# Will this change to a Trainium2 kernel pass its check?

The kernel runs 3 model parts in a row (fastc, vitl, phimoe) on the 8 cores of one Trainium2 chip. It is written with Tile and Bass and kept as a source tree under src/, which a build step joins into one file. The check builds it, runs it in the instruction-level simulator with the race detector on, and compares the outputs with a reference. The source before the change passes.

## The change

~~~diff
--- a/src/common/columns.py
+++ b/src/common/columns.py
@@ -8,7 +8,7 @@
         rows += spare
         assert rows <= 128
         self.name, self.vectors, self.n = name, vectors, rows
-        self.rows = m.arena.at(name + "_rows", [rows, 128], BF16, offset)
+        self.rows = m.arena.at(name + "_rows", [128, 128], BF16, offset)
         self.cols = m.arena.at(name + "_cols", [128, rows], F32, offset + 256)
     def load(self, m, done, queue, more=()):
         moves = [(self.rows[self.at[k] : self.at[k] + v.shape[0] // 128, :], v.rearrange("(k p) -> k p", p=128)) for k, v in self.vectors]
@@ -18,7 +18,7 @@
         done.more[(sem, 16 * (len(moves) + len(more)))] = [self.rows]
     def turn(self, m, bank, scaled=(), line=None):
         out = m.arena.bank16(bank)[:, 0 : self.n]
-        t = m.pe.did(m.nc.tensor.transpose(out, self.rows[:, :], m.const.ident[0 : self.n, 0 : self.n]))
+        t = m.pe.did(m.nc.tensor.transpose(out, self.rows[0 : self.n, :], m.const.ident[0 : self.n, 0 : self.n]))
         if line is m.act:
             m.act.wait(t)
             return m.act.did(m.nc.scalar.copy(out=self.cols[:, :], in_=out))
--- a/src/fastc/ffn.py
+++ b/src/fastc/ffn.py
@@ -6,8 +6,7 @@
 from src.fastc.config import GROUPS, HIDDEN, ROWS
 TILES = 6
 def add_bias(m, out, rows, r, n):
-    k = rows.shape[0]
-    return m.nc.tensor.matmul(out, lhsT=rows[:, :], rhs=m.const.ident[0:k, r : r + 1].to_broadcast([k, n]), start=False, stop=True)
+    return m.nc.tensor.matmul(out, lhsT=rows[:, :], rhs=m.const.ident[:, r : r + 1].to_broadcast([128, n]), start=False, stop=True)
 def up_group(m, f, g, up, columns, key, hT, banks):
     nc, pe, act, ticks = m.nc, m.pe, m.act, []
     for first in range(0, 16, TILES):
--- a/src/fastc/start.py
+++ b/src/fastc/start.py
@@ -39,8 +39,10 @@
 def start(m, f, stream):
     nc, pe, act, pool = m.nc, m.pe, m.act, m.pool
     with section(m, "zeros") as done:
-        m.dve.did(nc.vector.memset(f.rows[:, :, :], 0.0))
-        done.dve = [f.rows]
+        for t in (f.early.rows[:, :], f.late.rows[:, :], f.rows[:, :, :]):
+            m.dve.did(nc.vector.memset(t, 0.0))
+        done.at((m.dve, 1), f.early.rows)
+        done.dve = [f.rows, f.late.rows]
     with section(m, "first_loads") as done:
         load_first(m, f, done)
         load_rest(m, f, done, stream)
~~~

## Review

The change widens the rows tile of Columns to 128 partitions and adds two memsets. What do the lines of src/common/columns.py show about where rows and cols lie and which queue and semaphore load them?

~~~text
$ cat -n src/common/columns.py | sed -n '1,60p'
1	from src.common.names import BF16, F32
2	class Columns:
3	    def __init__(self, m, name, vectors, offset, spare=0):
4	        self.at, rows = {}, 0
5	        for key, v in vectors:
6	            self.at[key] = rows
7	            rows += v.shape[0] // 128
8	        rows += spare
9	        assert rows <= 128
10	        self.name, self.vectors, self.n = name, vectors, rows
11	        self.rows = m.arena.at(name + "_rows", [rows, 128], BF16, offset)
12	        self.cols = m.arena.at(name + "_cols", [128, rows], F32, offset + 256)
13	    def load(self, m, done, queue, more=()):
14	        moves = [(self.rows[self.at[k] : self.at[k] + v.shape[0] // 128, :], v.rearrange("(k p) -> k p", p=128)) for k, v in self.vectors]
15	        sem = m.tc.alloc_semaphore("in_" + self.name)
16	        for out, src in [*moves, *more]:
17	            queue.dma_start(out=out, in_=src).then_inc(sem, 16)
18	        done.more[(sem, 16 * (len(moves) + len(more)))] = [self.rows]
19	    def turn(self, m, bank, scaled=(), line=None):
20	        out = m.arena.bank16(bank)[:, 0 : self.n]
21	        t = m.pe.did(m.nc.tensor.transpose(out, self.rows[:, :], m.const.ident[0 : self.n, 0 : self.n]))
22	        if line is m.act:
23	            m.act.wait(t)
24	            return m.act.did(m.nc.scalar.copy(out=self.cols[:, :], in_=out))
25	        m.dve.wait(t)
26	        t = m.dve.did(m.nc.vector.tensor_copy(out=self.cols[:, :], in_=out))
27	        for key, k, n, factor in scaled:
28	            m.dve.wait(t)
29	            c = self.cols[:, self.at[key] + k : self.at[key] + k + n]
30	            t = m.dve.did(m.nc.vector.tensor_scalar(c, c, factor, None, m.alu.mult))
31	        return t
32	    def __call__(self, key, k=0):
33	        c = self.at[key] + k
34	        return self.cols[:, c : c + 1]
~~~

Lines 11 and 12 place rows at offset and cols 256 bytes later, and lines 13 to 18 load rows by DMA on a passed queue without any wait inside load. What do the lines of src/fastc/start.py show about what stands between the zeros section and the loads into early.rows and late.rows?

~~~text
$ cat -n src/fastc/start.py | sed -n '1,80p'
1	from src.common.engines import section
2	from src.common.names import ACT, ALU
3	from src.common.stream import hold
4	from src.common.warm import keep_warm
5	from src.fastc.config import EPS, GROUPS, HALO, OWN, ROWS, TAPS
6	def load_first(m, f, done):
7	    nc, x, edge = m.nc, m.ins["fastc_x"], m.tc.alloc_semaphore("in_edges")
8	    in_x = m.tc.alloc_semaphore("in_x")
9	    q, pid, p = nc.sync, m.pid, nc.scalar.partition_id()
10	    for queue, out, first, n in ((q, f.xin[HALO:ROWS, 0, :], pid * OWN, 80), (nc.scalar, f.xin[0:80, 1, :], p * OWN + 80, 80),
11	                                 (q, f.xin[0:HALO, 0, :], ((pid + 7) & 7) * OWN + (OWN - HALO), HALO), (nc.scalar, f.xin[80:ROWS, 1, :], ((p + 1) & 7) * OWN, HALO)):
12	        queue.dma_start(out=out, in_=x[m.ds(first, n), :]).then_inc(in_x, 16)
13	    f.early.load(m, done, nc.scalar)
14	    f.taps.load(m, done, nc.scalar)
15	    table = nc.inline_tensor(m.np.array([[r > 0, r < 7] for r in range(8)], dtype="float32"), name="fc_edges")
16	    q.dma_start(out=f.mask[:, :], in_=table[m.ds(pid, 1), :].to_broadcast([128, 2])).then_inc(edge, 16)
17	    done.more.update({(in_x, 64): [f.xin], (edge, 16): [f.mask]})
18	def load_rest(m, f, done, stream):
19	    q, i = m.nc.sync, m.ins
20	    in_rows, in_angles = (m.tc.alloc_semaphore("in_" + k) for k in ("rows", "angles"))
21	    stream.emit(done, 0, 1)
22	    for k in f.row_at:
23	        m.nc.scalar.dma_start(out=f.row_in(k), in_=i["fastc_" + k][0:512].unsqueeze(0)).then_inc(in_rows, 16)
24	    r = f.late.n - 8
25	    f.late.load(m, done, q, [(f.late.rows[r : r + 8, 64 * c : 64 * c + 64], i["fastc_b_" + k].rearrange("(h e) -> h e", e=64)) for c, k in enumerate("qk")])
26	    for j, k in enumerate(("fastc_cos", "fastc_sin")):
27	        q.dma_start(out=f.angles[:, j, :, :], in_=i[k].rearrange("(g p) n -> p g n", p=80)).then_inc(in_angles, 16)
28	    stream.emit(done, 2, 3)
29	    done.more.update({(in_rows, 16 * len(f.row_at)): [f.rows], (in_angles, 32): [f.angles]})
30	def load_small(m, f, v, h):
31	    with section(m, "load_small") as done:
32	        hold(m, (f.mix_got,))
33	        in_out, q = m.tc.alloc_semaphore("in_out_rows"), m.nc.sync
34	        for k, t in f.bc.items():
35	            q.dma_start(out=t[:, :], in_=m.ins["fastc_" + k].unsqueeze(0).to_broadcast([ROWS, 512])).then_inc(in_out, 16)
36	        done.more[(in_out, 32)] = [*f.bc.values(), f.mix_got]
37	        v.load(m, done)
38	        h.load(m, done)
39	def start(m, f, stream):
40	    nc, pe, act, pool = m.nc, m.pe, m.act, m.pool
41	    with section(m, "zeros") as done:
42	        m.dve.did(nc.vector.memset(f.rows[:, :, :], 0.0))
43	        done.dve = [f.rows]
44	    with section(m, "first_loads") as done:
45	        load_first(m, f, done)
46	        load_rest(m, f, done, stream)
47	    with section(m, "constants") as done:
48	        f.norm.clear(m)
49	        m.const.make(m)
50	        done.pool = [*m.const.all(), f.norm.mv]
51	    with section(m, "first_norm") as done:
52	        keep_warm(m, 11)
53	        pe.did(nc.tensor.matmul(m.arena.bank(0)[:, 0:128], lhsT=m.const.ident[:, :], rhs=m.const.ident[:, :], start=True, stop=True))
54	        act.did(nc.scalar.activation(out=f.rinv[:, 0:1], in_=m.const.half[0:ROWS, 0:1], func=ACT.Silu))
55	        for g, t in enumerate(f.norm.norm_both(m, [lambda g=g: (f.xin[:, g, :], None) for g in range(GROUPS)], EPS)):
56	            done.at(t, f.norm.xn[g])
57	        done.pe = [m.const.ident, m.const.pick, m.arena.pairs[0]]
58	        done.act = [m.const.half, f.rinv]
59	        done.dve = [f.xin, *f.norm.own()]
60	        done.pool = [m.const.half, f.norm.mv, f.norm.rstd]
61	class Meanwhile:
62	    def __init__(self, m, f):
63	        self.m, self.f = m, f
64	    def before(self):
65	        m, f = self.m, self.f
66	        ticks = [c.turn(m, bank, scaled) for c, bank, scaled in ((f.early, 5, ()), (f.taps, 4, (("taps", 0, 36, 0.5),)))]
67	        m.act.wait(ticks[0])
68	        m.dve.wait(ticks[1])
69	    def emit(self):
70	        m, f, nc, dve = self.m, self.f, self.m.nc, self.m.dve
71	        for k in range(4):
72	            for j in range(TAPS):
73	                dve.did(nc.vector.tensor_scalar(f.diag[:, k, j, :], m.const.ident[:, :], f.taps("taps", 4 * j + k), None, ALU.mult))
74	        zero = [dve.did(nc.vector.memset(t, 0.0)) for t in (f.rot[:, :], f.qT[:, :], f.kT[:, :])][-1]
75	        dve.wait(zero)
76	        dve.did(nc.vector.memset(f.kT[64:65, :], 1.0))
77	        dve.did(nc.vector.memset(f.V[:, :, 64:65], 1.0))
78	        for a in (0, 64):
79	            dve.did(nc.vector.tensor_copy(out=f.rot[a : a + 32, a + 32 : a + 64], in_=m.const.ident[a : a + 32, a : a + 32]))
80	            dve.did(nc.vector.tensor_copy(out=f.rot[a + 32 : a + 64, a : a + 32], in_=m.const.minus[a + 32 : a + 64, a + 32 : a + 64]))
~~~

Lines 41 to 46 put the memset in section zeros and the loads in first_loads, with no explicit wait between; the change also passes a tuple of m.dve and 1 to done.at. What do the lines of src/common/engines.py show about section, done.at, done.dve, done.more and did?

~~~text
$ cat -n src/common/engines.py | sed -n '1,80p'
1	from contextlib import contextmanager
2	class Line:
3	    def __init__(self, sem, engine):
4	        self.engine, self.sem, self.n, self.seen = engine, sem, 0, {}
5	    def did(self, ins):
6	        ins.then_inc(self.sem, 1)
7	        self.n += 1
8	        return self, self.n
9	    def wait(self, *ticks):
10	        for tick in ticks:
11	            if tick is None:
12	                continue
13	            line, n = tick
14	            if self.seen.get(line, 0) < n:
15	                self.engine.wait_ge(line.sem, n)
16	                self.seen[line] = n
17	    def now(self):
18	        return self, self.n
19	class Done:
20	    def __init__(self):
21	        self.pe, self.act, self.dve, self.pool, self.more = [], [], [], [], {}
22	    def at(self, tick, *tensors):
23	        line, n = tick
24	        self.more.setdefault((line.sem, n), []).extend(tensors)
25	@contextmanager
26	def section(m, name):
27	    lines = {"pe": m.pe, "act": m.act, "dve": m.dve, "pool": m.pool}
28	    for line in lines.values():
29	        line.n, line.seen = 0, {}
30	    done, table = Done(), {}
31	    with m.tc.tile_critical(name=name, done=table):
32	        yield done
33	        for key, line in lines.items():
34	            tensors = getattr(done, key)
35	            assert line.n > 0 or not tensors, (name, key)
36	            if line.n:
37	                table.setdefault((line.sem, line.n), []).extend(whole(t) for t in tensors)
38	        for key, tensors in done.more.items():
39	            table.setdefault(key, []).extend(whole(t) for t in tensors)
40	def whole(t):
41	    return t[(slice(None),) * len(t.shape)]
42	class Banks:
43	    def __init__(self, m, banks):
44	        self.m, self.banks, self.turn, self.free = m, banks, 0, {}
45	    def take(self):
46	        b = self.banks[self.turn % len(self.banks)]
47	        self.turn += 1
48	        self.m.pe.wait(self.free.get(b))
49	        return b
50	    def give(self, b, tick):
51	        self.free[b] = tick
~~~

Lines 5 to 40 show that did counts per engine and restarts at each section, and that done.at adds a key of semaphore and count to the table of tile_critical. Hazards to weigh: unwritten partitions read, overlap of the larger tiles, a load that does not wait for the memset of its tile. Which lines of src/ build Columns, call add_bias, or use rows?

~~~text
$ grep -rnE 'Columns\(|add_bias|\.rows\b|Columns' src
src/vitl/state.py:1:from src.common.columns import Columns
src/vitl/state.py:12:        self.cols = Columns(m, "vl", [(k, i["vitl_" + k]) for k in keys], COLS)
src/vitl/fold.py:27:        done.pe += [v.cols.rows]
src/common/columns.py:2:class Columns:
src/common/columns.py:11:        self.rows = m.arena.at(name + "_rows", [rows, 128], BF16, offset)
src/common/columns.py:14:        moves = [(self.rows[self.at[k] : self.at[k] + v.shape[0] // 128, :], v.rearrange("(k p) -> k p", p=128)) for k, v in self.vectors]
src/common/columns.py:18:        done.more[(sem, 16 * (len(moves) + len(more)))] = [self.rows]
src/common/columns.py:21:        t = m.pe.did(m.nc.tensor.transpose(out, self.rows[:, :], m.const.ident[0 : self.n, 0 : self.n]))
src/common/norms.py:4:        self.rows, self.groups, self.width, self.p = rows, groups, width, slice(first, first + rows)
src/common/norms.py:46:        self.m, self.done, self.rows, self.p, self.free = m, done, rows, p or slice(0, rows), [None, None]
src/common/norms.py:52:                to = m.arena.bank16(6 + i)[:, j * self.rows : (j + 1) * self.rows]
src/common/norms.py:58:        return self.m.arena.bank16(6 + i)[:, 0 : half * self.rows].rearrange("p (k t) -> p k t", t=self.rows)
src/common/norms.py:60:        m, half, ticks, cols = self.m, tiles // 2, [], cols or slice(0, self.rows)
src/phimoe/state.py:1:from src.common.columns import Columns
src/phimoe/state.py:9:        self.cols = Columns(m, "ph", [(k, i["phimoe_" + k]) for k in ("g_a", "b_a")], COLS, spare=2)
src/phimoe/state.py:57:        self.cols.load(m, done, q, [(self.cols.rows[r + j : r + j + 1, c : c + 64], i[k]) for j, k in enumerate(("phimoe_cos", "phimoe_sin")) for c in (0, 64)])
src/phimoe/prepare.py:31:        done.pe = [h.keys, h.cols.rows, h.tiles16, m.const.ident, *m.arena.pairs[0:3]]
src/fastc/start.py:25:    f.late.load(m, done, q, [(f.late.rows[r : r + 8, 64 * c : 64 * c + 64], i["fastc_b_" + k].rearrange("(h e) -> h e", e=64)) for c, k in enumerate("qk")])
src/fastc/start.py:29:    done.more.update({(in_rows, 16 * len(f.row_at)): [f.rows], (in_angles, 32): [f.angles]})
src/fastc/start.py:42:        m.dve.did(nc.vector.memset(f.rows[:, :, :], 0.0))
src/fastc/start.py:43:        done.dve = [f.rows]
src/fastc/start.py:102:        done.pe += [f.taps.rows, f.late.rows, f.trig]
src/fastc/state.py:1:from src.common.columns import Columns
src/fastc/state.py:12:        self.early = Columns(m, "fc_early", [(k, v(k)) for k in KEYS_EARLY], COLS)
src/fastc/state.py:13:        self.late = Columns(m, "fc", [(k, v(k)) for k in KEYS], COLS + 384, spare=8)
src/fastc/state.py:14:        self.taps = Columns(m, "fc_taps", [("taps", v("taps").rearrange("j f -> (j f)"))], COLS + 1024)
src/fastc/state.py:15:        self.rows = at("fc_rows", [128, 2, 512], BF16, BROW)
src/fastc/state.py:63:        return self.rows[p : p + 1, c, :]
src/fastc/state.py:66:        return self.rows[:, c, :], p // 32
src/fastc/conv.py:7:from src.fastc.ffn import add_bias
src/fastc/conv.py:37:            last = add_bias(m, ps, f.late.rows, first + 4 * half + t, ROWS)
src/fastc/conv.py:85:        done.pe = [f.mix_got, m.const.ident, m.const.pick, f.rows, f.late.rows, f.hT, f.pw1, f.u, f.diag, f.pw2, *m.arena.pairs[0:3]]
src/fastc/ffn.py:8:def add_bias(m, out, rows, r, n):
src/fastc/ffn.py:20:            last = add_bias(m, ps, columns.rows, columns.at[key] + t, ROWS)
src/fastc/ffn.py:55:        done.pe += [up, *down, f.rows, columns.rows, m.const.ident, m.const.pick, f.hid, f.hT, m.arena.pairs[2]]
src/fastc/qkv.py:7:from src.fastc.ffn import add_bias
src/fastc/qkv.py:21:                last = add_bias(m, ps, f.late.rows, first + 4 * i + a, HALF)
src/fastc/qkv.py:44:        done.pe = [*s.xn, f.late.rows, m.const.ident, f.hT, f.wqk, f.rot, f.raw, *m.arena.pairs[0:2]]
src/fastc/qkv.py:58:        done.pe = [m.const.pick, f.rows, f.hT, f.wv, m.arena.pairs[2]]
~~~

Columns is built in five places: fastc early, late and taps, vitl cols and phimoe cols; add_bias is called in conv.py line 37, ffn.py line 20 and qkv.py line 21, on late.rows or columns.rows. The arena places early, late and taps. Which lines of src/ define the method at of the arena, bank16, or set early, late and taps?

~~~text
$ grep -rnE 'def at\(|def bank16|\.early\b|\.late\b|\.taps\b' src
src/common/arena.py:10:    def at(self, name, shape, dtype, offset):
src/common/arena.py:18:    def bank16(self, i):
src/common/engines.py:22:    def at(self, tick, *tensors):
src/fastc/start.py:13:    f.early.load(m, done, nc.scalar)
src/fastc/start.py:14:    f.taps.load(m, done, nc.scalar)
src/fastc/start.py:24:    r = f.late.n - 8
src/fastc/start.py:25:    f.late.load(m, done, q, [(f.late.rows[r : r + 8, 64 * c : 64 * c + 64], i["fastc_b_" + k].rearrange("(h e) -> h e", e=64)) for c, k in enumerate("qk")])
src/fastc/start.py:66:        ticks = [c.turn(m, bank, scaled) for c, bank, scaled in ((f.early, 5, ()), (f.taps, 4, (("taps", 0, 36, 0.5),)))]
src/fastc/start.py:73:                dve.did(nc.vector.tensor_scalar(f.diag[:, k, j, :], m.const.ident[:, :], f.taps("taps", 4 * j + k), None, ALU.mult))
src/fastc/start.py:91:        f.late.turn(m, 0, line=act)
src/fastc/start.py:102:        done.pe += [f.taps.rows, f.late.rows, f.trig]
src/fastc/start.py:103:        done.act += [f.trig, f.angles, f.wqk, f.wq, f.wk, f.late.cols, f.trigT, m.arena.pairs[0]]
src/fastc/start.py:104:        done.at(self.made, f.diag, f.taps.cols, m.const.ident, m.const.minus, f.rot, f.qT, f.kT, f.V)
src/fastc/state.py:12:        self.early = Columns(m, "fc_early", [(k, v(k)) for k in KEYS_EARLY], COLS)
src/fastc/state.py:13:        self.late = Columns(m, "fc", [(k, v(k)) for k in KEYS], COLS + 384, spare=8)
src/fastc/state.py:14:        self.taps = Columns(m, "fc_taps", [("taps", v("taps").rearrange("j f -> (j f)"))], COLS + 1024)
src/fastc/state.py:57:        return (self.early if key in KEYS_EARLY else self.late)(key, k)
src/fastc/state.py:59:        c = self.late.n - 8 + h
src/fastc/state.py:60:        return self.late.cols[:, c : c + 1]
src/fastc/conv.py:30:    (rows, at), first = f.row("b_pw1"), f.late.at["b_pw1"]
src/fastc/conv.py:37:            last = add_bias(m, ps, f.late.rows, first + 4 * half + t, ROWS)
src/fastc/conv.py:85:        done.pe = [f.mix_got, m.const.ident, m.const.pick, f.rows, f.late.rows, f.hT, f.pw1, f.u, f.diag, f.pw2, *m.arena.pairs[0:3]]
src/fastc/conv.py:86:        done.act = [f.hT, f.gate, f.late.cols, m.arena.pairs[0]]
src/fastc/conv.py:87:        done.dve = [f.x, *s.own(), *s.xn, f.hT, f.late.cols, f.gate, f.u, f.mask, m.arena.pairs[1]]
src/fastc/ffn.py:29:    rows, columns = 16 // len(down), f.early if tag == "f1" else f.late
src/fastc/qkv.py:11:    first = f.late.n - 8
src/fastc/qkv.py:21:                last = add_bias(m, ps, f.late.rows, first + 4 * i + a, HALF)
src/fastc/qkv.py:44:        done.pe = [*s.xn, f.late.rows, m.const.ident, f.hT, f.wqk, f.rot, f.raw, *m.arena.pairs[0:2]]
src/fastc/qkv.py:45:        done.act = [f.hT, f.raw, f.late.cols, m.arena.pairs[0]]
src/fastc/qkv.py:46:        done.dve = [f.hT, f.late.cols, f.trigT, f.raw, f.straight, f.turned, f.qk, m.arena.pairs[1]]
~~~

The grep pointed to src/common/arena.py lines 10 and 18 for at and bank16. What do these lines show about how a tile of a given shape and offset is placed?

~~~text
$ cat -n src/common/arena.py | sed -n '1,40p'
1	from src.common.names import BF16, F32
2	SLAB_BYTES = 212_000
3	BANK = 512
4	class Arena:
5	    def __init__(self, nc):
6	        self.nc = nc
7	        self.base = (nc.sbuf_base + 31) // 32 * 32
8	        self.slab = nc.alloc_sbuf_tensor("slab", [128, SLAB_BYTES // 4], F32)
9	        self.pairs = [nc.alloc_psum_tensor(f"banks{2 * i}{2 * i + 1}", [128, 2, BANK], F32) for i in range(4)]
10	    def at(self, name, shape, dtype, offset):
11	        size = 4 if dtype == F32 else 2
12	        for n in shape[1:]:
13	            size *= n
14	        assert offset % 32 == 0 and offset + size <= SLAB_BYTES, (name, offset, size)
15	        return self.nc.alloc_sbuf_tensor_at(name, shape, dtype, offset=self.base + offset)
16	    def bank(self, i):
17	        return self.pairs[i // 2][:, i % 2, :]
18	    def bank16(self, i):
19	        return self.bank(i).bitcast(BF16)
~~~

Early, late and taps all have tiles starting at partition 0, since arena line 15 passes no start partition. Which lines of docs describe tile_critical with done, and the count keys?

~~~text
$ grep -rnE 'done=|tile_critical' docs
(library or docs, not printed)
~~~

The grep in docs pointed to programming-models/02-tile.md, lines 118 to 160, for sections with done, where values count from the entry. What do these lines state about which engine waits for which tensor?

~~~text
$ cat -n docs/trainium-docs/programming-models/02-tile.md | sed -n '116,172p'
(library or docs, not printed)
~~~

The memsets and the loads are ordered: by 02-tile.md line 153, in a section with done Tile holds a body instruction back until earlier work on its own operands is through, and holds later code back, where it depends on what the body does with a tile in the list, until the value given for that tile is reached. The caller of up_group decides which rows tile the widened matmul reads. What do the lines of src/fastc/ffn.py show about add_bias and rows?

~~~text
$ cat -n src/fastc/ffn.py | sed -n '1,75p'
1	from src.common.consts import add_row
2	from src.common.engines import Banks, section
3	from src.common.names import ACT, ALU
4	from src.common.norms import Turner, in_turn
5	from src.common.warm import stay_warm
6	from src.fastc.config import GROUPS, HIDDEN, ROWS
7	TILES = 6
8	def add_bias(m, out, rows, r, n):
9	    k = rows.shape[0]
10	    return m.nc.tensor.matmul(out, lhsT=rows[:, :], rhs=m.const.ident[0:k, r : r + 1].to_broadcast([k, n]), start=False, stop=True)
11	def up_group(m, f, g, up, columns, key, hT, banks):
12	    nc, pe, act, ticks = m.nc, m.pe, m.act, []
13	    for first in range(0, 16, TILES):
14	        b, n = banks.take(), min(TILES, 16 - first)
15	        for t in range(first, first + n):
16	            ps = m.arena.bank(b)[:, (t - first) * ROWS : (t - first + 1) * ROWS]
17	            for i, k in enumerate(in_turn(4)):
18	                pe.wait(hT[k])
19	                nc.tensor.matmul(ps, lhsT=up[:, k, t * 128 : (t + 1) * 128], rhs=f.hT[:, g, k, :], start=i == 0, stop=False)
20	            last = add_bias(m, ps, columns.rows, columns.at[key] + t, ROWS)
21	        act.wait(pe.did(last))
22	        src, out = m.arena.bank(b)[:, 0 : n * ROWS], f.hid[:, g, first : first + n, :].rearrange("p k t -> p (k t)")
23	        t = act.did(nc.scalar.activation(out=out, in_=src, func=ACT.Silu))
24	        banks.give(b, t)
25	        ticks += [t] * n
26	    return ticks
27	def ffn(m, f, x, tag, up, down, meanwhile, tail, now=(0, 1)):
28	    nc, pe, act, s = m.nc, m.pe, m.act, f.norm
29	    rows, columns = 16 // len(down), f.early if tag == "f1" else f.late
30	    row, at = f.row("b_" + tag + "down")
31	    with section(m, "ffn_" + tag) as done:
32	        meanwhile.before()
33	        turner, banks, hid = Turner(m, done, ROWS), Banks(m, (0, 1, 2, 3)), []
34	        for g in range(GROUPS):
35	            turner.flip(lambda k: s.xn[g][0:ROWS, 128 * k : 128 * k + 128], 4)
36	            done.at(pe.now(), s.xn[g])
37	            hT = turner.scaled(f.hT[:, g, :, :], 4, lambda k: f.cols("g_" + tag, k), lambda k: f.cols("b_" + tag, k))
38	            if g == 0:
39	                meanwhile.emit()
40	            hid.append(up_group(m, f, g, up, columns, f"b_{tag}up", hT, banks))
41	        meanwhile.later(hid[1][0])
42	        for pair in m.arena.pairs[0:2]:
43	            done.at(pe.now(), pair)
44	            done.at(act.now(), pair)
45	        for g in range(GROUPS):
46	            ps = m.arena.bank(4 + g)[0:ROWS, :]
47	            add_row(m, ps, row, at, ROWS)
48	            for k in range(16):
49	                pe.wait(hid[g][k])
50	                last = nc.tensor.matmul(ps, lhsT=f.hid[:, g, k, :], rhs=down[k // rows][:, k % rows, :], start=False, stop=k == 15)
51	            made = pe.did(last)
52	            if g in now:
53	                join(m, f, done, x, g, made, tail)
54	        meanwhile.end()
55	        done.pe += [up, *down, f.rows, columns.rows, m.const.ident, m.const.pick, f.hid, f.hT, m.arena.pairs[2]]
56	        done.act += [columns.cols, f.hT, f.hid]
57	        done.dve += [f.x, *s.own(), f.hT, columns.cols] + [x] * (x is not f.x)
58	        done.pool += [s.rstd, s.mv, m.const.half]
59	        meanwhile.last(done)
60	def join(m, f, done, x, g, made, tail):
61	    m.dve.wait(made)
62	    t = m.dve.did(m.nc.vector.scalar_tensor_tensor(f.x[:, g, :], m.arena.bank(4 + g)[0:ROWS, :], 0.5, x[:, g, :], ALU.mult, ALU.add))
63	    done.at(t, m.arena.pairs[2])
64	    tail(done, g, t)
65	def then_norm(m, f, eps):
66	    def tail(done, g, tick):
67	        done.at(f.norm.norm(m, g, f.x[:, g, :], eps, tick), f.norm.xn[g])
68	    return tail
~~~

The constants decide the shape of ident, whose full partition range the changed add_bias reads. What do the lines of src/common/consts.py show about the shapes and who writes ident?

~~~text
$ cat -n src/common/consts.py | sed -n '1,40p'
1	from src.common.names import ALU, BF16, F32
2	WIDE = 168
3	class Consts:
4	    def __init__(self, m, offset):
5	        at = m.arena.at
6	        self.ident = at("ident", [128, 128], BF16, offset)
7	        self.minus = at("minus", [128, 128], BF16, offset + 256)
8	        self.pick = at("pick", [128, 4, WIDE], BF16, offset + 512)
9	        self.half = at("half", [128, 8], F32, offset + 512 + 8 * WIDE)
10	    def make(self, m):
11	        g, pool = m.nc.gpsimd, m.pool
12	        pool.wait(pool.did(g.memset(self.ident[:, :], 0.0)))
13	        first = pool.did(g.affine_select(out=self.ident[:, :], in_=self.ident[:, :], compare_op=ALU.not_equal, fill=1.0, base=0,
14	                                         pattern=[[-1, 128]], channel_multiplier=1))
15	        pool.did(g.memset(self.half[:, :], -0.5))
16	        pool.wait(pool.did(g.memset(self.pick[:, :, :], 0.0)))
17	        pool.did(g.affine_select(out=self.pick[:, :, :], in_=self.pick[:, :, :], compare_op=ALU.not_equal, fill=1.0, base=0,
18	                                 pattern=[[-32, 4], [0, WIDE]], channel_multiplier=1))
19	        pool.wait(first)
20	        pool.did(g.tensor_scalar(self.minus[:, :], self.ident[:, :], -1.0, None, ALU.mult))
21	    def all(self):
22	        return [self.ident, self.minus, self.pick, self.half]
23	def add_row(m, out, rows, j, n, first=True, last=False):
24	    return m.nc.tensor.matmul(out, lhsT=m.const.pick[:, j, 0:n], rhs=rows, start=first, stop=last)
~~~

Lines 12 to 14 of consts.py write ident fully. Does the changed kernel pass the check?

## Verdict

1. The change widens the rows tile of each Columns to 128 partitions, clears early.rows and late.rows, and lets add_bias contract over 128 partitions. Before, rows had n partitions, filled by DMA, and add_bias read those.
2. Unwritten reads: add_bias is called in ffn.py 20, conv.py 37 and qkv.py 21, on early.rows or late.rows, both cleared. taps, vl and ph rows are not cleared, but columns.py 21 then reads rows 0 to n. ident is fully written (consts.py 12 to 14). Zero rows add zero.
3. Memset against load: the zeros section lists early at DVE count 1, late and f.rows at 3. The body makes three increments, so both values are true. By 02-tile.md line 153 the DMAs of first_loads into these tiles wait for the listed counts, and the keys of the zeros section list the whole tiles.
4. Semaphore: the counts in done are taken from section entry.
5. Blocking: the memsets stand first on DVE in start; the loads into the cleared tiles wait for them, and no memset waits for a load in the lines printed, so no cycle is seen.
6. Overlap: arena.at starts tiles at partition 0 and size per partition is unchanged, so no new pair of tiles overlaps, though a pair that already overlapped may share more partitions.
7. The weightiest risk, the load passing its memset, is closed by step 3.

Forecast: passes.

## The check

~~~text
tile_stack_fastc_vitl_phimoe.py: 35 modules, 1498 lines
Relative error of output 0 in the simulator: 3.693e-03
Relative error of output 1 in the simulator: 4.536e-03
Relative error of output 2 in the simulator: 5.417e-03
1 passed
~~~

## What the pass rests on

The kernel passed, and no race was reported. The order of the memset and the loads of late.rows likely rests on the count under which that tile is listed. Which library lines describe RaceCondition?

~~~text
$ grep -rnE 'RaceCondition|race_detect|race detector' lib/concourse
(library or docs, not printed)
~~~

Which lines of docs describe the race detector?

~~~text
$ grep -rnE '[Rr]ace detect|RaceCondition|vector clock|happens-before' docs
(library or docs, not printed)
~~~

The library grep pointed to race_detector.pyi, lines 41 to 141, for RaceCondition. Do its comments show whether a wait for a low count orders later increments that were already made?

~~~text
$ cat -n lib/concourse/race_detector.pyi | sed -n '1,80p'
(library or docs, not printed)
~~~

The same stub goes on with a method whose docstring names RaceCondition at line 141. What do lines 81 to 160 state about the order that a wait gives?

~~~text
$ cat -n lib/concourse/race_detector.pyi | sed -n '81,160p'
(library or docs, not printed)
~~~

Those lines did not show whether a low wait covers later increments already made. Tile gets from the listed count the point at which late.rows is finished. What does the check report if late.rows is listed at DVE count 1, before its own memset is counted?

The listed count of late.rows in the zeros section guards its bytes between the DVE memset and the DMA loads that load_rest issues on SP. The memset of late.rows is the second increment, and the list names count 3. If late.rows is listed at count 1, Tile likely makes the SP loads wait for the memset of early.rows alone. Then nothing orders the second memset with the DMA writes to the same rows, and the race detector should raise RaceCondition; the build likely accepts it, since the largest listed value stays 3.

~~~diff
--- a/src/fastc/start.py
+++ b/src/fastc/start.py
@@ -41,8 +41,8 @@
     with section(m, "zeros") as done:
         for t in (f.early.rows[:, :], f.late.rows[:, :], f.rows[:, :, :]):
             m.dve.did(nc.vector.memset(t, 0.0))
-        done.at((m.dve, 1), f.early.rows)
-        done.dve = [f.rows, f.late.rows]
+        done.at((m.dve, 1), f.early.rows, f.late.rows)
+        done.dve = [f.rows]
     with section(m, "first_loads") as done:
         load_first(m, f, done)
         load_rest(m, f, done, stream)
~~~

The build likely succeeds, and the run should stop with a RaceCondition between the DVE memset of fc_rows of late (second memset) and an SP DMA write into late.rows.

~~~text
tile_stack_fastc_vitl_phimoe.py: 35 modules, 1498 lines
E   concourse.bass_interp.WorkerRaceCondition: Worker process crashed during simulation: 1 (exit code 1), 2 (exit code 1), 3 (exit code 1), 4 (exit code 1), 5 (exit code 1), 6 (exit code 1), 7 (exit code 1), 8 (exit code 1)
E   Worker 1 raised bass_rust.RaceCondition: Single-core race (core 0)
E   WRITE(timed_kernel/fc_rows_104) without proper synchronization with prior op WRITE(timed_kernel/fc_rows_104) which is DVE instruction #2, but this WRITE is only synchronized with DVE instructions through #1. The current op is SDMA packets on HWDGE queue of SP (qSPDynamicHW) engines 0,1,2,3 (#8 on engine 0).
E   Prior Instruction I-248 : DVE Memset out=[dt.uint32@timed_kernel/fc_rows_104_set:[[64, 128], [1, 64]]] mode=Const constant=0  update:S[did_dve]++1 layer=timed_kernel
E   Current Instruction I-276 :  SP DMACopy wait:S[did_dve]>=1 out=[dt.bfloat16@timed_kernel/fc_rows_104_set:[[128, 4], [1, 128]]] in=[dt.bfloat16@fastc_g_a_set:[[128, 4], [1, 128]]] queue=qSPDynamicHW mode=Copy oob_is_err=True cce_op=AluOpType.bypass single_packet=False ant_dge_precooked=True  update:S[in_fc]+=16 layer=timed_kernel
E   Prior WRITE AP: PhysicalAccessPattern(ap=[[64, 128], [1, 64]], offset=0, dtype=dt.uint32, dynamic_ap_info=None, memref='timed_kernel/fc_rows_104', memsetref='timed_kernel/fc_rows_104_set', shape_register=None, bass_ap=None)
E   Current WRITE AP: PhysicalAccessPattern(ap=[[128, 4], [1, 128]], offset=0, dtype=dt.bfloat16, dynamic_ap_info=None, memref='timed_kernel/fc_rows_104', memsetref='timed_kernel/fc_rows_104_set', shape_register=None, bass_ap=None)
E   Shadow view of prior WRITE:7
E   Shadow view of current WRITE:135
E   Prior Instruction Traceback:
E     File "test_sim_stack_fastc_vitl_phimoe.py", line 1161, in test_tile_stack_fastc_vitl_phimoe
E       _rtest()
E     File "test_sim_stack_fastc_vitl_phimoe.py", line 867, in test_tile_stack_fastc_vitl_phimoe
E       _ret = tile_stack_fastc_vitl_phimoe_kernel(tc, ins, outs)
E     File "src/main.py:12, in tile_stack_fastc_vitl_phimoe_kernel
E       schedule__run(common_machine__Machine(tc, ins, outs))
E     File "src/schedule.py:81, in schedule__run
E       schedule__fastc(m, f, v, h, stream)
E     File "src/schedule.py:24, in schedule__fastc
E       fastc_start__start(m, f, stream)
E     File "src/fastc/start.py:43, in fastc_start__start
E       m.dve.did(nc.vector.memset(t, 0.0))
E   Current Instruction Traceback:
E     File "test_sim_stack_fastc_vitl_phimoe.py", line 1161, in test_tile_stack_fastc_vitl_phimoe
E       _rtest()
E     File "test_sim_stack_fastc_vitl_phimoe.py", line 867, in test_tile_stack_fastc_vitl_phimoe
E       _ret = tile_stack_fastc_vitl_phimoe_kernel(tc, ins, outs)
E     File "src/main.py:12, in tile_stack_fastc_vitl_phimoe_kernel
E       schedule__run(common_machine__Machine(tc, ins, outs))
E     File "src/schedule.py:81, in schedule__run
E       schedule__fastc(m, f, v, h, stream)
E     File "src/schedule.py:24, in schedule__fastc
E       fastc_start__start(m, f, stream)
E     File "src/fastc/start.py:48, in fastc_start__start
E       fastc_start__load_rest(m, f, done, stream)
E     File "src/fastc/start.py:25, in fastc_start__load_rest
E       f.late.load(m, done, q, [(f.late.rows[r : r + 8, 64 * c : 64 * c + 64], i["fastc_b_" + k].rearrange("(h e) -> h e", e=64)) for c, k in enumerate("qk")])
E     File "src/common/columns.py:17, in load
E       queue.dma_start(out=out, in_=src).then_inc(sem, 16)
E   caused by RuntimeError: in instruction I-276: OpDebugInfo(OpDebugInfoData { op_name: None, tensorizer_id: None, filename: Some("tile_stack_fastc_vitl_phimoe.py"), lineno: Some(688), bass_funcname: Some("common_columns__Columns.load"), kernel_name: Some("test_tile_stack_fastc_vitl_phimoe:timed_kernel"), 
E   (The other workers' errors are in this exception's `raised`, and on stderr.)
1 failed
~~~

## Why

In src/fastc/start.py the zeros section clears early.rows, late.rows and f.rows with three DVE memsets, and first_loads then loads into them by DMA. The change lists early.rows at DVE count 1 and the other two at count 3, so none is listed before the count of its own memset, and this version passed. With late.rows listed at count 1, an SP load into it waited for did_dve>=1, and the run ended in RaceCondition against its memset, DVE instruction #2. The runs do not isolate the listings of early.rows and f.rows, the zero fill that add_bias reads, or the slice in Columns.turn.

In these runs, the versions that passed listed each tile cleared in zeros no earlier than the count of its own memset, and the one that listed late.rows one count before its memset raced.

Read before the verdict: src/common/columns.py:1-60, src/fastc/start.py:1-80, src/common/engines.py:1-80, src/common/arena.py:1-40, docs/trainium-docs/programming-models/02-tile.md:116-172, src/fastc/ffn.py:1-75, src/common/consts.py:1-40.
